# Will this change to a Trainium2 kernel pass its check?

The kernel runs 3 model parts in a row (pe, gru, lumina) on the 8 cores of one Trainium2 chip. It is written with Tile and Bass and kept as a source tree under src/, which a build step joins into one file. The check builds it, runs it in the instruction-level simulator with the race detector on, and compares the outputs with a reference. The source before the change passes.

## The change

~~~diff
--- a/src/common/norm.py
+++ b/src/common/norm.py
@@ -41,4 +41,22 @@
     k.act.after(k.dve, m)
     marks = [(line, affine(k, line, out[:, i], c[:, i], gain(i), bias(i))) for i, line in ((i, (k.dve, k.act)[i % 2]) for i in range(chunks))]
     return marks[-2:]
+def short_norm(k, x_mark, x, xb, c, sq, ln, rstd, chunks, n, width, eps, banks, out, gain, bias, idle):
+    nc, sb = k.nc, k.sb
+    wide = lambda column: column.unsqueeze(2).broadcast_to([P, chunks, n])
+    row = lambda ap: ap.unsqueeze(1).broadcast_to([P, chunks, n])
+    total = sums(k, [(xb[:, i], k.dve, x_mark - 1) for i in range(chunks)], banks[0], n)
+    idle(0)
+    k.dve.after(k.pe, total)
+    k.dve.after(k.dve, x_mark)
+    centred = k.dve.chain(nc.vector.scalar_tensor_tensor(out=c, in0=row(sb.bank(banks[0])[:, 0:n]), scalar=-1.0 / width, in1=x, op0=ALU.mult, op1=ALU.add))
+    k.act.after(k.dve, centred)
+    squared = k.act.mark(nc.scalar.activation(out=sq, in_=c, func=ACT.Square))
+    total = sums(k, [(sq[:, i], k.act, squared) for i in range(chunks)], banks[1], n)
+    idle(1)
+    m = root(k, banks[1], n, total, width, eps, ln, rstd)
+    k.dve.chain(nc.vector.tensor_mul(c, c, wide(gain)))
+    k.dve.after(k.act, m)
+    k.dve.chain(nc.vector.tensor_mul(c, c, row(rstd)))
+    return k.dve.mark(nc.vector.tensor_add(out, c, wide(bias)))
 
--- a/src/lumina/output.py
+++ b/src/lumina/output.py
@@ -30,16 +30,13 @@
     twice = sb.l_xT[:, :, :].rearrange("p c t -> p (c t)").unsqueeze(1).broadcast_to([P, 2, XC * OWN])
     x2 = sb.l_x2[:, :, :].rearrange("p (two c) t -> p two (c t)", two=2)
     k.dve.after(k.act, x_mark)
+    k.dve.mark(nc.vector.tensor_tensor(out=sb.l_x2b[:, :, :].rearrange("p (two c) t -> p two (c t)", two=2), in0=x2, in1=twice, op=ALU.add))
     x2_mark = k.dve.mark(nc.vector.tensor_tensor(out=x2, in0=x2, in1=twice, op=ALU.add))
-    k.act.after(k.dve, x2_mark)
-    copied = k.act.mark(nc.scalar.copy(sb.l_x2b[:, :, :], sb.l_x2[:, :, :]))
-    h2 = norm.feature_norm(
-        k, sb.l_x2[:, :, :], x2_mark, [(sb.l_x2b[:, i], k.act, copied) for i in range(KC)], sb.l_c[:, :, :], sb.l_sq2[:, :, :], sb.l_rstd[:, 1], sb.l_rstd[:, 0],
-        KC, OWN, WIDTH, sb.k_eps[:, 1:2], BANKS_NORM, sb.l_h2[:, :, :], lambda i: sb.l_g2[:, i : i + 1], lambda i: mod.vector(k, SHIFT_M, i),
-        lambda i: warm(k, BANK_SPARE, (4, 6)[i]),
+    h2 = norm.short_norm(
+        k, x2_mark, sb.l_x2[:, :, :], sb.l_x2b[:, :, :], sb.l_c[:, :, :], sb.l_sq2[:, :, :], sb.l_rstd[:, 1], sb.l_rstd[:, 0], KC, OWN, WIDTH,
+        sb.k_eps[:, 1:2], BANKS_NORM, sb.l_h2[:, :, :], sb.l_g2[:, :], mod.vector(k, SHIFT_M, 0, KC), lambda i: warm(k, BANK_SPARE, (3, 5)[i]),
     )
-    for line, mark in h2:
-        k.pool.after(line, mark)
+    k.pool.after(k.dve, h2)
     k.x.gather("h2", sb.l_h2all[:, :, :, :].rearrange("p r c t -> p r (c t)"), sb.l_h2[:, :, :].rearrange("p c t -> p (c t)"), (k.pool, "att"))
     warm(k, BANK_SPARE, 16)
     return x2_mark
--- a/src/schedule.py
+++ b/src/schedule.py
@@ -19,6 +19,7 @@
         g, late, early = gru.run(k, entry)
         x = enter.norm_and_send(k, g, late)
         wide, narrow = mlp.rows(k, y)
+        k.x.arrived(k.pool, "nall")
         y0.send(k, 0, 128, sb.pe_y0n[:, 0], (k.act, wide))
         y0.send(k, 128, 32, sb.pe_y0n[0:32, 1], (k.dve, narrow))
         y1.send(k, 64, 32, sb.g_y1[0:32, 1], (k.act, late))
@@ -33,6 +34,7 @@
     with passage(k, "middle", plan.MIDDLE_USE):
         x2 = lumina.middle(k, x)
         sent = k.x.sent
+        k.x.arrived(k.sp, "h2")
     y0.store(k, k.outs[0], 10, 0)
     with passage(k, "tail", plan.TAIL_USE, (y2,)):
         rows = mlp_of_lumina.run(k, x2, sent)
~~~

## Review

The change adds short_norm, builds l_x2b by a second add on the vector engine, and adds two k.x.arrived lines in src/schedule.py. This read of src/schedule.py asks in which order the passages, sends, gathers and waits are issued around those two new lines.

~~~text
$ cat -n src/schedule.py | sed -n '1,70p'
1	from concourse import mybir
2	from src.common.results import Rows
3	from src.common.sections import passage, trunk
4	from src.gru import layer as gru
5	from src.lumina import enter, plan
6	from src.lumina import layer as lumina
7	from src.lumina import mlp as mlp_of_lumina
8	from src.pe import layer as pe
9	from src.pe import mlp
10	def run(k):
11	    with k.tc.manual_schedule(engines={mybir.EngineType.SP}):
12	        stages(k)
13	def stages(k):
14	    sb = k.sb
15	    y0, y1, y2 = Rows(k, "y0", 160, 1024), Rows(k, "y1", 96, 768), Rows(k, "y2", 32, 1536)
16	    with trunk(k, "trunk"):
17	        y, entry = pe.run(k)
18	        angles = lumina.Angles(k)
19	        g, late, early = gru.run(k, entry)
20	        x = enter.norm_and_send(k, g, late)
21	        wide, narrow = mlp.rows(k, y)
22	        y0.send(k, 0, 128, sb.pe_y0n[:, 0], (k.act, wide))
23	        y0.send(k, 128, 32, sb.pe_y0n[0:32, 1], (k.dve, narrow))
24	        y1.send(k, 64, 32, sb.g_y1[0:32, 1], (k.act, late))
25	        y1.send(k, 0, 64, sb.g_y1[0:64, 0], (k.act, early()))
26	        angles.make(k)
27	    with passage(k, "heads", plan.HEADS_USE, (y0, y1)):
28	        lumina.prefetch_late(k)
29	        lumina.heads(k, angles.mark)
30	        y1.arrived(k, k.sp)
31	        y0.arrived(k, k.sp)
32	    y1.store(k, k.outs[1], 6, 0)
33	    with passage(k, "middle", plan.MIDDLE_USE):
34	        x2 = lumina.middle(k, x)
35	        sent = k.x.sent
36	    y0.store(k, k.outs[0], 10, 0)
37	    with passage(k, "tail", plan.TAIL_USE, (y2,)):
38	        rows = mlp_of_lumina.run(k, x2, sent)
39	        y2.send(k, 0, 32, sb.l_yn[:, :], *rows)
40	        k.x.departed(k.pool, k.x.sent)
41	        y2.arrived(k, k.sp)
42	    y2.store(k, k.outs[2], 2, 0)
~~~

src/schedule.py lines 16 to 42 show the order: trunk, heads, middle, tail, with the new waits landing after line 21 and after line 35. This grep asks where arrived, departed, gather and sent are defined and used across src/.

~~~text
$ grep -rnE 'arrived|departed|\.gather\(|\.sent\b|def gather' src
src/pe/output.py:28:        k.x.arrived(k.pe, f"mix{j}")
src/pe/layer.py:44:    k.x.arrived(k.sp, "mix2")
src/pe/layer.py:62:        k.x.departed(line, k.x.sent)
src/schedule.py:30:        y1.arrived(k, k.sp)
src/schedule.py:31:        y0.arrived(k, k.sp)
src/schedule.py:35:        sent = k.x.sent
src/schedule.py:40:        k.x.departed(k.pool, k.x.sent)
src/schedule.py:41:        y2.arrived(k, k.sp)
src/common/results.py:14:    def arrived(self, k, line):
src/common/results.py:16:            k.x.arrived(line, key)
src/common/exchange.py:4:        self.left, self.sent = tc.alloc_semaphore("exchange_left"), 0
src/common/exchange.py:8:            self.arrived(*behind)
src/common/exchange.py:11:        self.sent += self.nc.gpsimd.remote_dma_broadcast_local_sem_inc
src/common/exchange.py:13:        return self.sent
src/common/exchange.py:14:    def gather(self, key, dst, src, behind=None):
src/common/exchange.py:18:    def arrived(self, line, key):
src/common/exchange.py:23:    def departed(self, line, sent):
src/lumina/reduce.py:6:    k.x.departed(line, free)
src/lumina/reduce.py:14:    k.x.arrived(k.pe, key)
src/lumina/output.py:43:    k.x.gather("h2", sb.l_h2all[:, :, :, :].rearrange("p r c t -> p r (c t)"), sb.l_h2[:, :, :].rearrange("p c t -> p (c t)"), (k.pool, "att"))
src/lumina/layer.py:9:    k.x.arrived(k.sp, "nall")
src/lumina/mlp.py:8:    k.x.arrived(k.pe, "h2")
src/lumina/mod.py:37:    k.x.gather("mod", sb.l_mod[:, :, :], sb.l_modown[:, :])
src/lumina/mod.py:41:    k.x.arrived(k.dve, "mod")
src/lumina/enter.py:34:    k.x.gather("nall", sb.l_nall[:, :, :, :].rearrange("p r c t -> p r (c t)"), sb.l_nT[:, :, :].rearrange("p c t -> p (c t)"), (k.pool, "mod"))
src/lumina/enter.py:57:        k.x.arrived(line, "nall")
~~~

The grep showed k.x.arrived defined in src/common/exchange.py line 18 and gather "nall" issued in src/lumina/enter.py line 34. This read of src/common/exchange.py asks how a gather, an arrived wait and its counts work.

~~~text
$ cat -n src/common/exchange.py | sed -n '1,26p'
1	class Exchange:
2	    def __init__(self, tc, nc):
3	        self.tc, self.nc = tc, nc
4	        self.left, self.sent = tc.alloc_semaphore("exchange_left"), 0
5	        self.came = {}
6	    def send(self, key, dst, src, behind=None, **pattern):
7	        if behind:
8	            self.arrived(*behind)
9	        sem = self.tc.alloc_semaphore(f"came_{key}")
10	        self.nc.gpsimd.remote_dma_broadcast_einops(dst, src, sem, self.left, **pattern)
11	        self.sent += self.nc.gpsimd.remote_dma_broadcast_local_sem_inc
12	        self.came[key] = (sem, 16)
13	        return self.sent
14	    def gather(self, key, dst, src, behind=None):
15	        return self.send(key, dst, src, behind, repeat="R p f -> S p R f")
16	    def scatter(self, key, dst, src, behind=None):
17	        return self.send(key, dst, src, behind, rearrange="R p S f -> S p R f")
18	    def arrived(self, line, key):
19	        sem, value = self.came[key]
20	        if line.seen.get(key, 0) < value:
21	            line.e.wait_ge(sem, value)
22	            line.seen[key] = value
23	    def departed(self, line, sent):
24	        if line.seen.get("left", 0) < sent:
25	            line.e.wait_ge(self.left, sent)
26	            line.seen["left"] = sent
~~~

src/common/exchange.py lines 18 to 22 show that arrived emits one wait per key and line, and skips it once line.seen holds that value. This read of src/lumina/enter.py asks which lines wait on "nall" and what precedes its gather.

~~~text
$ cat -n src/lumina/enter.py | sed -n '1,62p'
1	from src.common import consts, norm, rope
2	from src.common.lines import Batch
3	from src.common.names import ALU, P
4	from src.lumina import load, mod
5	from src.lumina.config import EPS, KC, SHIFT_A, XC
6	BANK_X, BANK_N, BANK_ANGLES = 5, 6, 7
7	def turn(k, rows, mark, bank, out, copier):
8	    ps = k.sb.bank_bf(bank)[:, 0 : XC * 32]
9	    k.pe.after(*mark)
10	    for c in range(XC):
11	        inst = k.nc.tensor.transpose(ps[:, c * 32 : (c + 1) * 32], rows[:, c * P : (c + 1) * P], k.sb.k_ident[0:32, 0:32])
12	    copier.after(k.pe, k.pe.mark(inst))
13	    copy = k.nc.scalar.copy if copier is k.act else k.nc.vector.tensor_copy
14	    return copier.mark(copy(out.rearrange("p c t -> p (c t)"), ps))
15	def norm_and_send(k, g, rows_mark):
16	    nc, sb = k.nc, k.sb
17	    y = sb.g_y1[0:32, 1]
18	    k.dve.after(k.act, rows_mark)
19	    for i in range(2):
20	        inst = nc.vector.bn_stats(sb.v_st[0:32, 0, i], y[:, 384 * i : 384 * i + 384])
21	    k.dve.chain(inst)
22	    stats = k.dve.mark(nc.vector.bn_aggr(sb.v_mv[0:32, 0], sb.v_st[0:32, 0].rearrange("p a b -> p (a b)")))
23	    rs = sb.v_rs[0:32, 0:1]
24	    k.pool.after(k.dve, stats)
25	    k.pool.chain(nc.gpsimd.tensor_scalar_add(rs, sb.v_mv[0:32, 0, 1:2], EPS))
26	    root = k.pool.mark(consts.inverse_root(k, rs, 1, 32))
27	    k.dve.after(k.pool, root)
28	    k.dve.after(k.dve, stats)
29	    n = k.dve.mark(nc.vector.tensor_scalar(out=sb.l_n[0:32, :], in0=y, scalar1=sb.v_mv[0:32, 0, 0:1], scalar2=rs, op0=ALU.subtract, op1=ALU.mult))
30	    k.pe.after(k.act, g.heads[6])
31	    k.pe.after(k.dve, g.tails[6])
32	    x = turn(k, y, (k.act, rows_mark), BANK_X, sb.l_xT[:, :, :], k.act)
33	    k.pool.after(k.dve, turn(k, sb.l_n[0:32, :], (k.dve, n), BANK_N, sb.l_nT[:, :, :], k.dve))
34	    k.x.gather("nall", sb.l_nall[:, :, :, :].rearrange("p r c t -> p r (c t)"), sb.l_nT[:, :, :].rearrange("p c t -> p (c t)"), (k.pool, "mod"))
35	    return x
36	def load_angles(k):
37	    batch = Batch(k.tc, "l_angles")
38	    k.pool.after(k.pe, k.down_done)
39	    load.angles(k, batch)
40	    return batch
41	def tables(k, batch):
42	    sb = k.sb
43	    batch.done(k.pool)
44	    angles = rope.Tables(sb.l_angx, BANK_ANGLES)
45	    angles.add(k, [(sb.l_angn[:, i], out[:, :].rearrange("p (c s b) -> p s c b", s=2, b=16)) for i, out in enumerate((sb.l_cosT, sb.l_sinT))])
46	    return angles.copied
47	def blank(k):
48	    nc, sb = k.nc, k.sb
49	    nc.vector.memset(sb.l_qa[64:128, :, :], 0.0)
50	    nc.vector.memset(sb.l_ka[64:128, :, :], 1.0)
51	    return k.dve.mark(nc.vector.memset(sb.l_va[:, :, :, :], 1.0))
52	def spread(k, gains):
53	    sb, marks = k.sb, []
54	    k.act.after(k.dve, gains)
55	    k.dve.after(k.dve, gains)
56	    for line in (k.dve, k.act):
57	        k.x.arrived(line, "nall")
58	    for c in range(KC):
59	        dst = sb.l_hT[:, c].rearrange("p (r t) -> p r t", t=32)
60	        line = (k.dve, k.act)[c % 2]
61	        marks.append((line, norm.affine(k, line, dst, sb.l_nall[:, :, c % XC], sb.l_g1[:, c : c + 1], mod.vector(k, SHIFT_A, c))))
62	    return marks
~~~

The line objects carry e and seen, as src/common/exchange.py lines 20 to 26 use them, and src/lumina/enter.py line 2 imports from src.common.lines. This read of src/common/lines.py asks what chain, mark and after emit and count.

~~~text
$ cat -n src/common/lines.py | sed -n '1,29p'
1	class Line:
2	    def __init__(self, tc, engine, name):
3	        self.e, self.name = engine, name
4	        self.sem = tc.alloc_semaphore(f"line_{name}")
5	        self.n = 0
6	        self.seen = {}
7	    def mark(self, inst):
8	        inst.then_inc(self.sem, 1)
9	        self.n += 1
10	        return self.n
11	    def chain(self, inst):
12	        value = self.mark(inst)
13	        self.after(self, value)
14	        return value
15	    def after(self, line, value):
16	        if value and self.seen.get(line.name, 0) < value:
17	            self.e.wait_ge(line.sem, value)
18	            self.seen[line.name] = value
19	class Batch:
20	    def __init__(self, tc, name):
21	        self.name, self.sem, self.n = name, tc.alloc_semaphore(f"batch_{name}"), 0
22	    def load(self, engine, out, in_):
23	        engine.dma_start(out=out, in_=in_).then_inc(self.sem, 16)
24	        self.n += 16
25	        return self
26	    def done(self, line):
27	        if line.seen.get(self.name, 0) < self.n:
28	            line.e.wait_ge(self.sem, self.n)
29	            line.seen[self.name] = self.n
~~~

src/common/lines.py lines 7 to 18 show that mark increments a line's own semaphore, chain adds a self wait, and after skips marks already seen. This read of src/common/norm.py asks what sums, root, affine and feature_norm order.

~~~text
$ cat -n src/common/norm.py | sed -n '1,43p'
1	from src.common.names import ACT, ALU, P
2	def affine(k, line, out, x, scale, shift):
3	    if line is k.act:
4	        return line.mark(k.nc.scalar.activation(out=out, in_=x, func=ACT.Identity, scale=scale, bias=shift))
5	    return line.mark(k.nc.vector.tensor_scalar(out=out, in0=x, scalar1=scale, scalar2=shift, op0=ALU.mult, op1=ALU.add))
6	def sums(k, parts, bank, n):
7	    ps = k.sb.bank(bank)[:, 0:n]
8	    for i, (part, line, mark) in enumerate(parts):
9	        k.pe.after(line, mark)
10	        inst = k.nc.tensor.matmul(ps, lhsT=k.sb.k_ones[:, :], rhs=part, start=(i == 0), stop=(i == len(parts) - 1))
11	    return k.pe.mark(inst)
12	def root(k, bank, n, mark, width, eps, ln, rstd):
13	    nc = k.nc
14	    k.act.after(k.pe, mark)
15	    m = k.act.mark(nc.scalar.activation(out=ln, in_=k.sb.bank(bank)[:, 0:n], func=ACT.Ln, scale=1.0 / width, bias=eps))
16	    k.act.after(k.act, m)
17	    m = k.act.mark(nc.scalar.activation(out=rstd, in_=ln, func=ACT.Exp, scale=-0.5))
18	    return m
19	def feature_norm(k, x, x_mark, parts, c, sq, ln, rstd, chunks, n, width, eps, banks, out, gain, bias, idle=None):
20	    nc, sb = k.nc, k.sb
21	    total = sums(k, parts, banks[0], n)
22	    mean = sb.bank(banks[0])[:, 0:n].unsqueeze(1).broadcast_to([P, chunks, n])
23	    k.dve.after(k.pe, total)
24	    k.dve.after(k.dve, x_mark)
25	    centred = k.dve.mark(nc.vector.scalar_tensor_tensor(out=c, in0=mean, scalar=-1.0 / width, in1=x, op0=ALU.mult, op1=ALU.add))
26	    if idle:
27	        idle(0)
28	    k.act.after(k.dve, centred)
29	    half = chunks // 2
30	    squares = []
31	    for a, b in ((0, half), (half, chunks)):
32	        m = k.act.mark(nc.scalar.activation(out=sq[:, a:b], in_=c[:, a:b], func=ACT.Square))
33	        squares += [(sq[:, i], k.act, m) for i in range(a, b)]
34	    total = sums(k, squares, banks[1], n)
35	    if idle:
36	        idle(1)
37	    m = root(k, banks[1], n, total, width, eps, ln, rstd)
38	    k.dve.after(k.act, m)
39	    k.dve.after(k.dve, centred)
40	    m = k.dve.chain(nc.vector.tensor_mul(c, c, rstd.unsqueeze(1).broadcast_to([P, chunks, n])))
41	    k.act.after(k.dve, m)
42	    marks = [(line, affine(k, line, out[:, i], c[:, i], gain(i), bias(i))) for i, line in ((i, (k.dve, k.act)[i % 2]) for i in range(chunks))]
43	    return marks[-2:]
~~~

src/common/lines.py settles how marks are counted; the caller's operands are still open. This read of src/lumina/output.py asks what produces l_x2 and x_mark and what follows h2.

~~~text
$ cat -n src/lumina/output.py | sed -n '1,45p'
1	from src.common import norm
2	from src.common.names import ALU, P
3	from src.common.warm import warm
4	from src.lumina import mod, reduce
5	from src.lumina.config import GATE_A, KC, OWN, SHIFT_M, TOKENS, WIDTH, XC
6	BANKS, BANK_SUM, BANKS_NORM, BANK_SPARE = (0, 1, 2, 6), 7, (3, 4), 5
7	def partials(k, mixed):
8	    nc, sb = k.nc, k.sb
9	    spreads = []
10	    for h in range(3):
11	        k.pe.after(k.dve, mixed[h])
12	    for i in range(2):
13	        k.stream.wait(k.pe, f"l_w_o{i}")
14	    for m in range(KC):
15	        ps = sb.bank(BANKS[m % 4])[:, 0:TOKENS]
16	        cols = slice(m * P, (m + 1) * P)
17	        if m >= 4:
18	            k.pe.after(*spreads[m - 4])
19	        nc.tensor.matmul(ps, lhsT=sb.l_w_o[:, 0, cols], rhs=sb.l_mix[:, 0], start=True, stop=False)
20	        mark = k.pe.mark(nc.tensor.matmul(ps, lhsT=sb.l_w_o[0:64, 1, cols], rhs=sb.l_mix[0:64, 1], start=False, stop=True))
21	        spreads.append(reduce.spread(k, m, ps, mark, 0))
22	    reduce.exchange(k, "att", spreads, "nall")
23	def finish(k, x_mark):
24	    nc, sb = k.nc, k.sb
25	    warm(k, BANK_SPARE, 20)
26	    att, mark = reduce.total(k, "att", BANK_SUM, [])
27	    gate = mod.vector(k, GATE_A, 0, KC).unsqueeze(2).broadcast_to([P, KC, OWN])
28	    k.dve.after(k.pe, mark)
29	    k.dve.chain(nc.vector.tensor_mul(sb.l_x2[:, :, :], att, gate))
30	    twice = sb.l_xT[:, :, :].rearrange("p c t -> p (c t)").unsqueeze(1).broadcast_to([P, 2, XC * OWN])
31	    x2 = sb.l_x2[:, :, :].rearrange("p (two c) t -> p two (c t)", two=2)
32	    k.dve.after(k.act, x_mark)
33	    x2_mark = k.dve.mark(nc.vector.tensor_tensor(out=x2, in0=x2, in1=twice, op=ALU.add))
34	    k.act.after(k.dve, x2_mark)
35	    copied = k.act.mark(nc.scalar.copy(sb.l_x2b[:, :, :], sb.l_x2[:, :, :]))
36	    h2 = norm.feature_norm(
37	        k, sb.l_x2[:, :, :], x2_mark, [(sb.l_x2b[:, i], k.act, copied) for i in range(KC)], sb.l_c[:, :, :], sb.l_sq2[:, :, :], sb.l_rstd[:, 1], sb.l_rstd[:, 0],
38	        KC, OWN, WIDTH, sb.k_eps[:, 1:2], BANKS_NORM, sb.l_h2[:, :, :], lambda i: sb.l_g2[:, i : i + 1], lambda i: mod.vector(k, SHIFT_M, i),
39	        lambda i: warm(k, BANK_SPARE, (4, 6)[i]),
40	    )
41	    for line, mark in h2:
42	        k.pool.after(line, mark)
43	    k.x.gather("h2", sb.l_h2all[:, :, :, :].rearrange("p r c t -> p r (c t)"), sb.l_h2[:, :, :].rearrange("p c t -> p (c t)"), (k.pool, "att"))
44	    warm(k, BANK_SPARE, 16)
45	    return x2_mark
~~~

src/lumina/output.py line 37 fed copied marks; src/common/norm.py lines 38 to 40 held the overwrite of c until after root. In short_norm the gain multiply on c precedes the wait on m and names no wait for squared. This read of src/common/sections.py asks whether passages order such accesses.

~~~text
$ cat -n src/common/sections.py | sed -n '1,14p'
1	from contextlib import contextmanager
2	def trunk(k, name):
3	    return k.tc.tile_critical(name=name)
4	@contextmanager
5	def passage(k, name, uses, rows=()):
6	    fin = k.tc.alloc_semaphore(f"fin_{name}")
7	    lines = (k.pe, k.act, k.dve, k.pool, k.sp)
8	    done = {(fin, len(lines)): k.sb.whole(uses)}
9	    done |= {(r.got, 1): [r.buf[:, :, :]] for r in rows}
10	    with k.tc.tile_critical(name=name, done=done):
11	        yield
12	        for line in lines:
13	            line.after(line, line.n)
14	            line.e.nop().then_inc(fin, 1)
~~~

Hazards so far: Square reading c against the gain multiply; l_x2 rewritten behind the l_x2b add; the "nall" wait ahead of y0.send; the "h2" wait on sp. This read of src/lumina/plan.py asks where l_c, l_sq2, l_x2 and l_x2b lie.

~~~text
$ cat -n src/lumina/plan.py | sed -n '1,69p'
1	from src.common.names import BF, F32, P
2	from src.pe.plan import A0
3	W0 = 68608
4	V0 = 4096
5	L0, L1 = A0, A0 + 29184 + 18048
6	ROWS = (
7	    ("l_w_qkv", W0, (P, 12, 576), BF, "down", "l_qkv"),
8	    ("l_w_o", W0 + 13824, (P, 2, 1536), BF, "down", "l_wo"),
9	    ("l_w_mod0", A0 + 29184, (P, 12, 640), BF, "wo", "wo"),
10	    ("l_w_mod3", A0 + 44544, (P, 12, 128), BF, "wo", "wo"),
11	    ("l_w_mod1", 4096, (P, 12, 256), BF, "att", "wo"),
12	    ("l_w_mod2", A0 + 20736, (P, 12, 128), BF, "wo", "wo"),
13	    ("l_w_gate", W0 + 47616, (P, 12, 512), BF, "gru", "l_ff"),
14	    ("l_w_up", W0 + 59904, (P, 12, 512), BF, "gru", "l_ff"),
15	    ("l_w_down", W0 + 72192, (P, 4, 1536), BF, "gru", "l_down"),
16	    ("l_silu", 3264, (P, 12), BF, "start", "wo"),
17	    ("l_modown", 3296, (P, 9), F32, "start", "gru"),
18	    ("l_mod", 3360, (P, 8, 9), F32, "start", "end"),
19	    ("l_g1", 3648, (P, 12), F32, "start", "end"),
20	    ("l_g2", 3712, (P, 12), F32, "start", "end"),
21	    ("l_th", 3776, (P, 12), F32, "start", "gru"),
22	    ("l_c0", 3872, (P, 12), F32, "start", "gru"),
23	    ("l_n", L0, (P, 768), BF, "l_in", "l_in"),
24	    ("l_nT", L0 + 1536, (P, 6, 32), BF, "l_in", "l_in"),
25	    ("l_nall", L0 + 7680, (P, 8, 6, 32), BF, "up", "l_in"),
26	    ("l_xT", L1, (P, 6, 32), BF, "l_in", "l_wo"),
27	    ("l_angx", W0 + 84480, (P, 8, 2, 32, 2), BF, "gru", "l_in"),
28	    ("l_angn", W0 + 86528, (P, 2, 2, 32), BF, "gru", "l_in"),
29	    ("l_cosT", W0 + 86784, (P, 256), BF, "gru", "l_qkv"),
30	    ("l_sinT", W0 + 87296, (P, 256), BF, "gru", "l_qkv"),
31	    ("l_recv", V0, (P, 8, 384), BF, "l_in", "l_down"),
32	    ("l_h2all", V0 + 6144, (P, 8, 12, 32), BF, "l_in", "l_ff"),
33	    ("l_hT", V0 + 12288, (P, 12, 256), BF, "l_in", "l_qkv"),
34	    ("l_sq", V0 + 18432, (P, 3, 256), BF, "l_qkv", "l_qkv"),
35	    ("l_rs", V0 + 19968, (P, 3, 256), F32, "l_qkv", "l_qkv"),
36	    ("l_ln", V0 + 23040, (P, 3, 256), F32, "l_qkv", "l_qkv"),
37	    ("l_qg", V0 + 26112, (P, 3, 256), BF, "l_qkv", "l_qkv"),
38	    ("l_t1", V0 + 27648, (P, 3, 256), BF, "l_qkv", "l_qkv"),
39	    ("l_t2", V0 + 29184, (P, 3, 256), BF, "l_qkv", "l_qkv"),
40	    ("l_qa", V0 + 30720, (P, 3, 256), BF, "l_in", "l_att"),
41	    ("l_ka", V0 + 32256, (P, 3, 256), BF, "l_in", "l_att"),
42	    ("l_va", V0 + 33792, (P, 2, 3, 128), BF, "l_in", "l_att"),
43	    ("l_PT", V0 + 35328, (P, 3, 2, 256), BF, "l_att", "l_att"),
44	    ("l_lnr", V0 + 38400, (P, 2, 256), F32, "l_att", "l_att"),
45	    ("l_rl", V0 + 40448, (P, 2, 256), F32, "l_att", "l_att"),
46	    ("l_m2", V0 + 42496, (P, 6), BF, "l_att", "l_att"),
47	    ("l_mix", V0 + 42528, (P, 2, 256), BF, "l_att", "l_wo"),
48	    ("l_send", V0 + 43552, (P, 8, 12, 32), BF, "l_wo", "l_down"),
49	    ("l_x2", V0 + 18432, (P, 12, 32), F32, "l_wo", "l_down"),
50	    ("l_x2b", V0 + 19968, (P, 12, 32), BF, "l_wo", "l_wo"),
51	    ("l_c", V0 + 20736, (P, 12, 32), F32, "l_wo", "l_wo"),
52	    ("l_sq2", V0 + 22272, (P, 12, 32), BF, "l_wo", "l_wo"),
53	    ("l_rstd", V0 + 23040, (P, 2, 32), F32, "l_wo", "l_wo"),
54	    ("l_h2", V0 + 23296, (P, 12, 32), BF, "l_wo", "l_wo"),
55	    ("l_hid", V0 + 24064, (P, 4, 256), BF, "l_ff", "l_down"),
56	    ("l_sg", V0 + 26112, (P, 2, 256), F32, "l_ff", "l_ff"),
57	    ("l_c2", V0 + 28160, (P, 12, 32), F32, "l_down", "l_down"),
58	    ("l_y", V0 + 29696, (P, 12, 32), BF, "l_down", "end"),
59	    ("l_yn", V0 + 30464, (32, 1536), BF, "l_down", "end"),
60	)
61	HEADS_USE = (
62	    "k_mats", "k_eps", "k_minus", "v_cols", "l_mod", "l_g1", "l_g2", "l_nall", "l_hT", "l_cosT", "l_sinT",
63	    "l_sq", "l_rs", "l_ln", "l_qg", "l_t1", "l_t2", "l_qa", "l_ka", "l_va", "l_PT", "l_lnr", "l_rl", "l_m2", "l_mix", "l_send", "l_recv", "l_w_qkv",
64	    "l_w_o", "l_w_gate", "l_w_up", "l_w_down",
65	)
66	MIDDLE_USE = ("k_mats", "k_eps", "l_mod", "l_g2", "l_recv", "l_x2", "l_xT", "l_x2b", "l_c", "l_sq2", "l_rstd", "l_h2", "l_h2all")
67	TAIL_USE = (
68	    "k_mats", "l_mod", "l_recv", "l_x2", "l_h2all", "l_w_gate", "l_w_up", "l_w_down", "l_sg", "l_hid", "l_send", "l_c2", "l_y", "l_yn",
69	)
~~~

src/lumina/plan.py lines 49 to 54 place l_x2, l_x2b, l_c, l_sq2, l_rstd and l_h2 back to back, and src/common/sections.py line 10 puts passages inside tile_critical. The idle callbacks call warm, whose body has not been printed. This read of src/common/warm.py asks which engine warm uses and whether it emits any wait on k.act for the vector line.

~~~text
$ cat -n src/common/warm.py | sed -n '1,4p'
1	def warm(k, bank, count):
2	    rhs = k.sb.k_mats[:, :, :].rearrange("p a b -> p (a b)")
3	    for _ in range(count):
4	        k.nc.tensor.matmul(k.sb.bank(bank), lhsT=k.sb.k_ident[:, :], rhs=rhs, start=True, stop=True)
~~~

src/common/warm.py lines 3 to 4 issue tensor matmuls into one bank, so warm adds no vector wait. The l_c hazard rests on who else touches l_c, l_sq2, l_x2 and l_x2b. This grep over the whole of src/ asks for lines naming these tiles and the feature_norm callers.

~~~text
$ grep -rnE 'sb\.l_c\b|l_sq2|l_x2b?\b|l_g2|feature_norm|l_rstd' src
src/pe/output.py:46:    return norm.feature_norm(
src/common/norm.py:19:def feature_norm(k, x, x_mark, parts, c, sq, ln, rstd, chunks, n, width, eps, banks, out, gain, bias, idle=None):
src/lumina/output.py:29:    k.dve.chain(nc.vector.tensor_mul(sb.l_x2[:, :, :], att, gate))
src/lumina/output.py:31:    x2 = sb.l_x2[:, :, :].rearrange("p (two c) t -> p two (c t)", two=2)
src/lumina/output.py:35:    copied = k.act.mark(nc.scalar.copy(sb.l_x2b[:, :, :], sb.l_x2[:, :, :]))
src/lumina/output.py:36:    h2 = norm.feature_norm(
src/lumina/output.py:37:        k, sb.l_x2[:, :, :], x2_mark, [(sb.l_x2b[:, i], k.act, copied) for i in range(KC)], sb.l_c[:, :, :], sb.l_sq2[:, :, :], sb.l_rstd[:, 1], sb.l_rstd[:, 0],
src/lumina/output.py:38:        KC, OWN, WIDTH, sb.k_eps[:, 1:2], BANKS_NORM, sb.l_h2[:, :, :], lambda i: sb.l_g2[:, i : i + 1], lambda i: mod.vector(k, SHIFT_M, i),
src/lumina/mlp.py:45:    y = k.dve.mark(nc.vector.tensor_add(sb.l_y[:, :, :], sb.l_c2[:, :, :], sb.l_x2[:, :, :]))
src/lumina/plan.py:20:    ("l_g2", 3712, (P, 12), F32, "start", "end"),
src/lumina/plan.py:49:    ("l_x2", V0 + 18432, (P, 12, 32), F32, "l_wo", "l_down"),
src/lumina/plan.py:50:    ("l_x2b", V0 + 19968, (P, 12, 32), BF, "l_wo", "l_wo"),
src/lumina/plan.py:52:    ("l_sq2", V0 + 22272, (P, 12, 32), BF, "l_wo", "l_wo"),
src/lumina/plan.py:53:    ("l_rstd", V0 + 23040, (P, 2, 32), F32, "l_wo", "l_wo"),
src/lumina/plan.py:62:    "k_mats", "k_eps", "k_minus", "v_cols", "l_mod", "l_g1", "l_g2", "l_nall", "l_hT", "l_cosT", "l_sinT",
src/lumina/plan.py:66:MIDDLE_USE = ("k_mats", "k_eps", "l_mod", "l_g2", "l_recv", "l_x2", "l_xT", "l_x2b", "l_c", "l_sq2", "l_rstd", "l_h2", "l_h2all")
src/lumina/plan.py:68:    "k_mats", "l_mod", "l_recv", "l_x2", "l_h2all", "l_w_gate", "l_w_up", "l_w_down", "l_sg", "l_hid", "l_send", "l_c2", "l_y", "l_yn",
src/lumina/mod.py:43:    return k.dve.mark(nc.vector.tensor_scalar_add(sb.l_g2[:, :], vector(k, GAIN_M, 0, KC), 1.0))
~~~

In that list l_c itself stands at src/lumina/output.py line 37 and src/lumina/plan.py line 66. This run is to answer whether the unordered overwrite of l_c is reported.

## Verdict

1. The change makes short_norm multiply c by gain on the vector engine before root's result is awaited, builds l_x2b on the vector engine, and adds waits for nall on pool and h2 on sp.
2. Before, norm.py line 38 made the vector engine wait for m. That mark follows both Square activations on the scalar engine, so line 40 could overwrite c.
3. Now centred releases Square on the scalar engine. Once the centring is issued, the vector engine waits only for centred (its own chain) before tensor_mul(c, c, wide(gain)); after(k.act, m) comes one line later. idle is warm, whose lines 3 to 4 are tensor matmuls, and root's waits are on act. Square's read of l_c and the multiply's write are unordered. The section is tile_critical (sections.py line 10). This fires as a data race.
4. x_mark - 1 is the l_x2b mark, since both marks are consecutive. The l_x2 rewrite behind that read is on one engine.
5. plan.py lines 49 to 54: l_x2 at 18432 plus 1536 ends at 19968, l_x2b plus 768 at 20736, l_c plus 1536 at 22272: no overlap.
6. nall: enter.py line 34 sends it on pool before the new wait, so no cycle is visible. h2 is gathered on pool without an sp mark (output.py line 43); deadlock is unlikely.

Forecast: data race.

## The check

~~~text
tile_stack_pe_gru_lumina.py: 44 modules, 1729 lines
E   concourse.bass_interp.WorkerRaceCondition: Worker process crashed during simulation: 1 (exit code 1), 2 (exit code 1), 3 (exit code 1), 4 (exit code 1), 5 (exit code 1), 6 (exit code 1), 7 (exit code 1), 8 (exit code 1)
E   Worker 1 raised bass_rust.RaceCondition: Single-core race (core 0)
E   WRITE(timed_kernel/l_c_216) without proper synchronization with prior op READ(timed_kernel/l_c_216) which is Activation instruction #228, but this WRITE is only synchronized with Activation instructions through #227.
E   Prior Instruction I-3923 : ACT Activation wait:S[fin_heads]>=5 out=[dt.bfloat16@timed_kernel/l_sq2_217_set:[[384, 128], [1, 384]]] in=[dt.float32@timed_kernel/l_c_216_set:[[384, 128], [1, 384]], 0, 1, 0] func=ActivationFunctionType.Square  update:S[line_act]++1 layer=timed_kernel
E   Current Instruction I-3946 : DVE TensorTensor wait:S[line_dve]>=229 out=[dt.float32@timed_kernel/l_c_216_set:[[384, 128], [1, 384]]] in=[dt.float32@timed_kernel/l_c_216_set:[[384, 128], [1, 384]], dt.float32@timed_kernel/l_g2_185_set:[[12, 128], [1, 12], [0, 32]]] op=AluOpType.mult  update:S[line_dve]++1 layer=timed_kernel
E   Prior READ AP: PhysicalAccessPattern(ap=[[384, 128], [1, 384]], offset=0, dtype=dt.float32, dynamic_ap_info=None, memref='timed_kernel/l_c_216', memsetref='timed_kernel/l_c_216_set', shape_register=None, bass_ap=None)
E   Current WRITE AP: PhysicalAccessPattern(ap=[[384, 128], [1, 384]], offset=0, dtype=dt.float32, dynamic_ap_info=None, memref='timed_kernel/l_c_216', memsetref='timed_kernel/l_c_216_set', shape_register=None, bass_ap=None)
E   Shadow view of prior READ:2283
E   Shadow view of current WRITE:2283
E   Prior Instruction Traceback:
E     File "test_sim_stack_pe_gru_lumina.py", line 1161, in test_tile_stack_pe_gru_lumina
E       _rtest()
E     File "test_sim_stack_pe_gru_lumina.py", line 867, in test_tile_stack_pe_gru_lumina
E       _ret = tile_stack_pe_gru_lumina_kernel(tc, ins, outs)
E     File "src/main.py:35, in tile_stack_pe_gru_lumina_kernel
E       schedule__run(k)
E     File "src/schedule.py:12, in schedule__run
E       schedule__stages(k)
E     File "src/schedule.py:35, in schedule__stages
E       x2 = lumina_layer__middle(k, x)
E     File "src/lumina/layer.py:24, in lumina_layer__middle
E       x2 = lumina_output__finish(k, x)
E     File "src/lumina/output.py:35, in lumina_output__finish
E       h2 = common_norm__short_norm(
E     File "src/common/norm.py:54, in common_norm__short_norm
E       squared = k.act.mark(nc.scalar.activation(out=sq, in_=c, func=common_names__ACT.Square))
E   Current Instruction Traceback:
E     File "test_sim_stack_pe_gru_lumina.py", line 1161, in test_tile_stack_pe_gru_lumina
E       _rtest()
E     File "test_sim_stack_pe_gru_lumina.py", line 867, in test_tile_stack_pe_gru_lumina
E       _ret = tile_stack_pe_gru_lumina_kernel(tc, ins, outs)
E     File "src/main.py:35, in tile_stack_pe_gru_lumina_kernel
E       schedule__run(k)
E     File "src/schedule.py:12, in schedule__run
E       schedule__stages(k)
E     File "src/schedule.py:35, in schedule__stages
E       x2 = lumina_layer__middle(k, x)
E     File "src/lumina/layer.py:24, in lumina_layer__middle
E       x2 = lumina_output__finish(k, x)
E     File "src/lumina/output.py:35, in lumina_output__finish
...
E     File "src/common/norm.py:58, in common_norm__short_norm
E       k.dve.chain(nc.vector.tensor_mul(c, c, wide(gain)))
E   caused by RuntimeError: in instruction I-3946: OpDebugInfo(OpDebugInfoData { op_name: None, tensorizer_id: None, filename: Some("tile_stack_pe_gru_lumina.py"), lineno: Some(484), bass_funcname: Some("common_norm__short_norm"), kernel_name: Some("test_tile_stack_pe_gru_lumina:timed_kernel"), 
E   (The other workers' errors are in this exception's `raised`, and on stderr.)
1 failed
~~~

## Finding the cause

The check answered that the l_c overwrite is reported: DVE I-3946, norm.py line 58, against Activation I-3923, norm.py line 54. This read of the changed src/common/norm.py asks for the exact lines where a wait on squared can stand.

~~~text
$ cat -n src/common/norm.py | sed -n '40,62p'
40	    m = k.dve.chain(nc.vector.tensor_mul(c, c, rstd.unsqueeze(1).broadcast_to([P, chunks, n])))
41	    k.act.after(k.dve, m)
42	    marks = [(line, affine(k, line, out[:, i], c[:, i], gain(i), bias(i))) for i, line in ((i, (k.dve, k.act)[i % 2]) for i in range(chunks))]
43	    return marks[-2:]
44	def short_norm(k, x_mark, x, xb, c, sq, ln, rstd, chunks, n, width, eps, banks, out, gain, bias, idle):
45	    nc, sb = k.nc, k.sb
46	    wide = lambda column: column.unsqueeze(2).broadcast_to([P, chunks, n])
47	    row = lambda ap: ap.unsqueeze(1).broadcast_to([P, chunks, n])
48	    total = sums(k, [(xb[:, i], k.dve, x_mark - 1) for i in range(chunks)], banks[0], n)
49	    idle(0)
50	    k.dve.after(k.pe, total)
51	    k.dve.after(k.dve, x_mark)
52	    centred = k.dve.chain(nc.vector.scalar_tensor_tensor(out=c, in0=row(sb.bank(banks[0])[:, 0:n]), scalar=-1.0 / width, in1=x, op0=ALU.mult, op1=ALU.add))
53	    k.act.after(k.dve, centred)
54	    squared = k.act.mark(nc.scalar.activation(out=sq, in_=c, func=ACT.Square))
55	    total = sums(k, [(sq[:, i], k.act, squared) for i in range(chunks)], banks[1], n)
56	    idle(1)
57	    m = root(k, banks[1], n, total, width, eps, ln, rstd)
58	    k.dve.chain(nc.vector.tensor_mul(c, c, wide(gain)))
59	    k.dve.after(k.act, m)
60	    k.dve.chain(nc.vector.tensor_mul(c, c, row(rstd)))
61	    return k.dve.mark(nc.vector.tensor_add(out, c, wide(bias)))
~~~

Those lines answered the question: line 58 follows root and precedes the wait on m at line 59, and squared is returned at line 54. This run asks whether a wait on squared ahead of line 58 cures the reported l_c race.

The message names a single-core race on l_c: the DVE TensorTensor multiply I-3946 (norm.py line 58) writes l_c while Activation #228, the Square I-3923 (line 54), may still read it. DVE is synchronized with Activation through #227, one short of the Square. Line 52 chains centred on DVE, which gives the printed wait on line_dve >= 229, and line 53 releases the scalar engine on that mark. Both engines may then proceed: line 54 reads c and line 58 overwrites it, and the wait on m stands at line 59, after the overwrite. The added line 58 of short_norm set it off, because feature_norm line 38 waited for m before its first overwrite at line 40.

~~~diff
--- a/src/common/norm.py
+++ b/src/common/norm.py
@@ -55,6 +55,7 @@
     total = sums(k, [(sq[:, i], k.act, squared) for i in range(chunks)], banks[1], n)
     idle(1)
     m = root(k, banks[1], n, total, width, eps, ln, rstd)
+    k.dve.after(k.act, squared)
     k.dve.chain(nc.vector.tensor_mul(c, c, wide(gain)))
     k.dve.after(k.act, m)
     k.dve.chain(nc.vector.tensor_mul(c, c, row(rstd)))
~~~

The wait on squared orders the Square read before the gain multiply, while the multiply can still overlap the second sum, Ln and Exp. The race on l_c should be gone and the kernel likely passes; the same-engine l_x2 rewrite is the remaining small doubt.

~~~text
tile_stack_pe_gru_lumina.py: 44 modules, 1730 lines
Relative error of output 0 in the simulator: 2.944e-03
Relative error of output 1 in the simulator: 3.911e-03
Relative error of output 2 in the simulator: 4.379e-03
1 passed
~~~

## Why

In src/common/norm.py, short_norm has Square on the scalar engine (line 54) read l_c, and the gain multiply on the vector engine (line 58) overwrites that tile. Both follow centred, but the vector engine's wait for m, line 59, comes after the multiply. The check raised RaceCondition: the multiply's write was synchronized with Activation instructions through #227, while Square was #228. The patch added one line, k.dve.after(k.act, squared), ahead of the multiply; with the rest of the change kept, the run passed, which bears out the missing wait as the cause.

Where the vector engine overwrote l_c in place, the order that failed had no wait of that engine on Square's mark or a later scalar-engine mark ahead of the first overwrite, and the orders that held had such a wait there.

Read before the verdict: src/schedule.py:1-70, src/common/exchange.py:1-26, src/lumina/enter.py:1-62, src/common/lines.py:1-29, src/common/norm.py:1-43, src/lumina/output.py:1-45, src/common/sections.py:1-14, src/lumina/plan.py:1-69, src/common/warm.py:1-4.
